# Will this change to a Trainium2 kernel pass its check?

The kernel runs 3 model parts in a row (switch, bloom560, glmedge) on the 8 cores of one Trainium2 chip. It is written with Tile and Bass and kept as a source tree under src/, which a build step joins into one file. The check builds it, runs it in the instruction-level simulator with the race detector on, and compares the outputs with a reference. The source before the change passes.

## The change

~~~diff
--- a/src/bloom560/attention.py
+++ b/src/bloom560/attention.py
@@ -1,16 +1,22 @@
+from src.bloom560.qkv import K, Q, TURNED, V, Projection
 from src.common.arena import BF
 from src.common.kernel import ACTF, ALU
 PHASES = ((0, 0), (1, 0), (0, 1), (1, 1))
 SLOTS = 4
-V = (slice(0, 128), slice(2, 130))
+ALL = (slice(0, 128), slice(2, 130))
 OWN = (slice(0, 64), slice(63, 127))
 SUM = (64, 127)
 class Phase:
-    def __init__(self, k, x, t):
-        self.k, self.x, self.t = k, x, t
+    def __init__(self, k, x, t, projections):
+        self.k, self.x, self.t, self.projections = k, x, t, projections
         self.h, self.c = PHASES[x]
         self.q, self.key = (k.a.qb2, k.a.kb2) if self.h else (k.a.qa2, k.a.ka2)
         self.tiles, self.keys = range(4 * self.c, 4 * self.c + 4), range(4 * self.c + 4)
+    def wait_for(self, *what):
+        for projection in self.projections[: self.c + 1]:
+            for m in what:
+                for counter, tick in projection.ticks[m]:
+                    counter.wait(self.k.nc.tensor, tick)
     def slot(self):
         s = self.t["s1"]
         self.t["s1"] += 1
@@ -20,6 +26,8 @@
         return s, self.k.a.bank(2 * (s % 2), 2)
     def score(self, i):
         k, a, nc = self.k, self.k.a, self.k.nc
+        if i == self.tiles[0]:
+            self.wait_for(Q, K)
         n, (s, out) = 128 * i + 128, self.slot()
         for x in range(0, n, 512):
             last = nc.tensor.matmul(out[:, x : min(n, x + 512)], self.q[:, 128 * i : 128 * i + 128], self.key[:, x : min(n, x + 512)], start=True, stop=True)
@@ -53,6 +61,7 @@
         lo = max(128 * j, 512 * c)
         n = 512 * c + 512 - lo
         if j == 0:
+            self.wait_for(TURNED)
             k.act.wait(nc.tensor, t["rows", self.x])
         if s >= 2:
             k.act.wait(nc.tensor, t["exp", s - 2])
@@ -74,7 +83,7 @@
         for i in range(first, 4 * c + 4):
             out = a.bank(6 + self.x % 2)[:, 128 * (i - 4 * c) : 128 * (i - 4 * c) + 128]
             p = a.pt2[:, s % SLOTS, 128 * (i - first) : 128 * (i - first) + 128]
-            last = nc.tensor.matmul(out, p, a.v2[:, j, V[self.h]], start=j == 0 and i == first, stop=i == j, skip_group_check=True)
+            last = nc.tensor.matmul(out, p, a.v2[:, j, ALL[self.h]], start=j == 0 and i == first, stop=i == j, skip_group_check=True)
         t["mix", s] = t["mixed", self.x] = k.pe(last)
     def finish(self):
         k, a, nc, v, dve, bank = self.k, self.k.a, self.k.nc, self.k.nc.vector, self.k.dve, 6 + self.x % 2
@@ -88,7 +97,7 @@
         k.pe.wait(nc.scalar, k.pe(last))
         mix = a.mix2[64 * self.h : 64 * self.h + 64, :, 64 * self.c : 64 * self.c + 64].rearrange("p s (b j) -> p b s j", b=2)
         self.t["sent", self.x] = k.act(nc.scalar.copy(mix, turned.rearrange("p (b s j) -> p b s j", b=2, s=8)))
-def beside(one, two):
+def beside(one, two, steps={}, tail=()):
     todo = [] if two is None else list(two.keys)
     behind = None
     for i in range(4):
@@ -100,26 +109,35 @@
             if behind is not None:
                 two.mix(behind)
             behind = j
+        if i in steps:
+            steps[i]()
     if one is not None:
         one.terms()
+    if tail:
+        tail[0]()
     if two is not None:
         two.mix(behind)
     if one is not None:
         one.rows()
+    if tail:
+        tail[1]()
     if two is not None:
         two.finish()
-def attention(k, project):
-    nc, t = k.nc, {"s1": 0, "s2": 0}
-    phases = [Phase(k, x, t) for x in range(4)]
-    def wait(ticks):
-        for counter, tick in ticks.values():
-            counter.wait(nc.tensor, tick)
-    wait(project(0))
-    beside(phases[0], None)
-    beside(phases[1], phases[0])
-    phases[1].slot(), phases[1].slot()
-    wait(project(1))
-    beside(phases[2], phases[1])
+def attention(k, loads):
+    t = {"s1": 0, "s2": 0}
+    one, two = Projection(k, 0, (0, 1, 3, 5)), Projection(k, 1, (3, 1, 6, 6))
+    phases = [Phase(k, x, t, (one, two)) for x in range(4)]
+    one.project(K)
+    one.project(Q)
+    one.project(V)
+    beside(phases[0], None, steps={3: one.turn})
+    def keys():
+        two.project(K, one.ticks[K])
+        k.pe.wait(k.nc.sync, k.pe.n)
+        loads()
+    beside(phases[1], phases[0], tail=(keys, lambda: two.project(Q, one.ticks[V])))
+    free = lambda: [(k.act, t["sent", 0])]
+    beside(phases[2], phases[1], steps={1: lambda: two.project(V, free()), 2: two.turn})
     beside(phases[3], phases[2])
     beside(None, phases[3])
 
--- a/src/bloom560/qkv.py
+++ b/src/bloom560/qkv.py
@@ -1,29 +1,32 @@
 from src.bloom560.config import KIN
 from src.common.arena import BF
 from src.common.kernel import ACTF, ALU, chain
-def project(k, c):
-    nc, a, pe, v, s = k.nc, k.a, k.pe, k.nc.vector, k.nc.scalar
-    z = (a.zall2_1 if c else a.zall2_0)[:].rearrange("p r k (b j) -> p k b r j", b=2)
-    cols, t = slice(512 * c, 512 * c + 512), {}
-    ticks = {}
-    for m in (1, 0, 2):
-        bank = a.bank(m)
-        ticks[m] = pe(chain(nc, bank.rearrange("p (b r j) -> p b r j", b=2, r=8), ((a.wqkv2[:, i, m, :], z[:, i, :, :, :]) for i in range(KIN))))
-        rows_a, rows_b = slice(0, 64), slice(64, 128)
-        pe.wait(s, ticks[m])
-        if m == 2:
-            vt_tick = k.act(s.activation(a.vt2[:, cols], bank, ACTF.Identity, bias=a.bias2[:, 2:3]))
-            continue
-        pe.wait(v, ticks[m])
-        tile_a, tile_b, bias, scale = (a.ka2, a.kb2, a.bias2[:, 1:2], 1.0) if m else (a.qa2, a.qb2, a.bias2[:, 0:1], 0.125)
-        first = a.bias2[rows_a, 1:2] if m else a.bias2[rows_a, 3:4]
-        t["kq"[m == 0] + "a"] = k.act, k.act(s.activation(tile_a[rows_a, cols], bank[rows_a, :], ACTF.Identity, bias=first, scale=scale))
-        t["kq"[m == 0] + "b"] = k.dve, k.dve(v.tensor_scalar(tile_b[rows_b, cols], bank[rows_b, :], bias[rows_b, :], scale, op0=ALU.add, op1=ALU.mult))
-    k.act.wait(nc.tensor, vt_tick)
-    vt = a.bank(3, dtype=BF)[:, 0:512]
-    for i in range(4):
-        last = nc.tensor.transpose(vt[:, 128 * i : 128 * i + 128], a.vt2[:, 512 * c + 128 * i : 512 * c + 128 * i + 128], a.ident[:])
-    pe.wait(s, pe(last))
-    t["v"] = k.act, k.act(s.copy(a.v2[:, 4 * c : 4 * c + 4, :].rearrange("p i (h e) -> p i h e", h=2)[:, :, :, 0:64], vt.rearrange("p (i h e) -> p i h e", i=4, h=2)))
-    return t
+Q, K, V, TURNED = range(4)
+class Projection:
+    def __init__(self, k, c, banks):
+        self.k, self.c, self.banks, self.ticks = k, c, banks, {}
+    def project(self, m, free=()):
+        k, a, c, nc, v, s = self.k, self.k.a, self.c, self.k.nc, self.k.nc.vector, self.k.nc.scalar
+        z = (a.zall2_1 if c else a.zall2_0)[:].rearrange("p r k (b j) -> p k b r j", b=2)
+        for counter, tick in free:
+            counter.wait(nc.tensor, tick)
+        cols, bank, head_a, head_b = slice(512 * c, 512 * c + 512), a.bank(self.banks[m]), slice(0, 64), slice(64, 128)
+        k.pe.wait(s, k.pe(chain(nc, bank.rearrange("p (b r j) -> p b r j", b=2, r=8), ((a.wqkv2[:, i, m, :], z[:, i, :, :, :]) for i in range(KIN)))))
+        if m == V:
+            self.ticks[V] = [(k.act, k.act(s.activation(a.vt2[:, cols], bank, ACTF.Identity, bias=a.bias2[:, 2:3])))]
+            return
+        k.pe.wait(v, k.pe.n)
+        tile_a, tile_b, scale, bias_a = (a.ka2, a.kb2, 1.0, a.bias2[:, 1:2]) if m == K else (a.qa2, a.qb2, 0.125, a.bias2[:, 3:4])
+        one = k.act(s.activation(tile_a[head_a, cols], bank[head_a, :], ACTF.Identity, bias=bias_a[head_a, :], scale=scale))
+        two = k.dve(v.tensor_scalar(tile_b[head_b, cols], bank[head_b, :], a.bias2[head_b, m : m + 1], scale, op0=ALU.add, op1=ALU.mult))
+        self.ticks[m] = [(k.act, one), (k.dve, two)]
+    def turn(self):
+        k, a, c, nc = self.k, self.k.a, self.c, self.k.nc
+        k.act.wait(nc.tensor, self.ticks[V][0][1])
+        vt = a.bank(self.banks[TURNED], dtype=BF)[:, 0:512]
+        for i in range(4):
+            last = nc.tensor.transpose(vt[:, 128 * i : 128 * i + 128], a.vt2[:, 512 * c + 128 * i : 512 * c + 128 * i + 128], a.ident[:])
+        k.pe.wait(nc.scalar, k.pe(last))
+        out = a.v2[:, 4 * c : 4 * c + 4, :].rearrange("p i (h e) -> p i h e", h=2)[:, :, :, 0:64]
+        self.ticks[TURNED] = [(k.act, k.act(nc.scalar.copy(out, vt.rearrange("p (i h e) -> p i h e", i=4, h=2))))]
 
--- a/src/bloom560/sections.py
+++ b/src/bloom560/sections.py
@@ -1,4 +1,4 @@
-from src.bloom560 import attention, front, load, mlp, outproj, prepare, qkv
+from src.bloom560 import attention, front, load, mlp, outproj, prepare
 from src.common.norm import LN_EXP
 from src.common.order import finished, section
 from src.common.warm import warm
@@ -19,7 +19,6 @@
         finished(k, k.dve, "z2t")
         prepare.pad(k)
 def attend(k):
-    nc = k.nc
     with section(
         k, "bloom_attention",
         pe="ps ident wqkv2 zall2_0 zall2_1 vt2 qa2 qb2 ka2 kb2 cc2 future pt2 v2 nat2 zeros",
@@ -28,25 +27,21 @@
         pool="strip3 odd3",
     ):
         glm_front.constants(k)
-        def project(c):
-            ticks = qkv.project(k, c)
-            if c:
-                k.pe.wait(nc.sync, k.pe.n)
-                load.load_up(k, (2, 7))
-                load.load_row_biases(k)
-                load.load_down(k, range(2, 5))
-            return ticks
-        warm(k, 3, 20)
-        attention.attention(k, project)
+        def loads():
+            load.load_up(k, (2, 7))
+            load.load_row_biases(k)
+            load.load_down(k, range(2, 6))
+        warm(k, 3, 16)
+        attention.attention(k, loads)
 def feed(k):
     nc = k.nc
     with section(
         k, "bloom_mlp",
         pe="ps zeros ones brow2 ident y0b got2 wo2 z3 h3t hid2 y1b odd3h " + " ".join(f"wu2_{i} wd2_{i}" for i in range(8)),
         act="ps mv2 shift2 z3 h3t gm2f bm2f hid2 cols y1b r3",
-        dve="ps st2 mv2 shift2 z3 h3t gm2f bm2f y1b junk3 r3 odd3 odd3r odd3h x4own strip3 own3 g3 g3f w3g w3u",
+        dve="ps st2 mv2 shift2 z3 h3t gm2f bm2f y1b junk3 r3 odd3 odd3r odd3h strip3 own3 g3 g3f w3g w3u",
     ):
-        late = load.load_down(k, (5, 6, 7))
+        late = load.load_down(k, (6, 7))
         gain = glm_load.load_gain(k)
         warm(k, 2, 12)
         ticks = outproj.project(k)
@@ -58,7 +53,10 @@
         k.pe.wait(nc.sync, k.pe.n)
         glm_load.load_down(k)
         nc.scalar.preload_act_table_set(LN_EXP)
-        glm_mlp.fold(k, loaded)
+        glm_mlp.fold(k, loaded, "gate", range(8))
+        glm_mlp.fold(k, loaded, "up", range(4))
         done = mlp.down(k, gelu, late)
         glm_front.turn(k, *glm_front.round_rows(k, done))
+        finished(k, k.dve, "x4own")
+        glm_mlp.fold(k, loaded, "up", range(4, 8))
 
--- a/src/common/exchange.py
+++ b/src/common/exchange.py
@@ -8,10 +8,14 @@
             inc = cc.remote_dma_broadcast_einops(out, in_, remote_sem=sem, local_sem=cc.sems[-1], **pattern)
             cc.wait_inc(sem, inc, acquire=[out])
             cc.wait_inc(cc.sems[-1], k.nc.gpsimd.remote_dma_broadcast_local_sem_inc, acquire_for_writing=[in_], block_collective=True)
-def to_rank0(k, tile, every, place, store):
+def on_rank0(k, work):
+    for arm in k.tc.SwitchCoreId([mybir.EngineType.SP], n=128):
+        if arm.logical % 8 == 0:
+            work()
+def to_rank0(k, tile, every, place):
     tc = k.tc
     with tc.collective(replica_groups=CORES, shared_outs=[every], sems=1, stream="outputs") as cc:
-        for arm in tc.SwitchCoreId([mybir.EngineType.Pool, mybir.EngineType.SP], n=128):
+        for arm in tc.SwitchCoreId([mybir.EngineType.Pool], n=128):
             rank = arm.logical % 8
             if rank:
                 peer = get_cc_xor_peer_info(arm.logical, rank, node_id_4=arm.node_id_4)
@@ -21,23 +25,23 @@
             cc.wait_entry_barrier(synchronizes=[])
             masks = [get_cc_xor_peer_info(arm.logical ^ r, r, node_id_4=arm.node_id_4).peer_dma_mask for r in range(1, 8)]
             cc.wait_inc(cc.sems[0], sum(mask.bit_count() for mask in masks), acquire=[every])
-            store()
 def rows_to_rank0(k, tile, every, out):
     sync, n = k.nc.sync, tile.shape[1]
     through_hbm = every is None
-    every = every if every is not None else k.nc.dram_tensor(f"{tile.display_name}_all", [8, 128, n], BF)
+    every = k.nc.dram_tensor(f"{tile.display_name}_all", [8, 128, n], BF) if through_hbm else every
     rows = out[:, :].rearrange("(b r j) f -> b j r f", b=4, r=8)
     def store():
         for b in range(4):
             sync.dma_start(out=rows[b, :, 0, :], in_=tile[32 * b : 32 * b + 32, :])
             part = every[1:, 32 * b : 32 * b + 32, :].rearrange("r j f -> j r f") if through_hbm else every[32 * b : 32 * b + 32, 1:, :]
             sync.dma_start(out=rows[b, :, 1:, :], in_=part)
-    place = (lambda rank: every[rank, :, :]) if through_hbm else (lambda rank: every[:, rank, :])
-    to_rank0(k, tile, every[:, :, :], place, store)
+    to_rank0(k, tile, every[:, :, :], (lambda rank: every[rank, :, :]) if through_hbm else (lambda rank: every[:, rank, :]))
+    return store
 def columns_to_rank0(k, tile, every, out):
     n = tile.shape[1]
     def store():
         k.nc.sync.dma_start(out=out[:, 0:n], in_=tile[:])
         k.nc.sync.dma_start(out=out[:, n:], in_=every[:, 1:, :].rearrange("p r f -> p (r f)"))
-    to_rank0(k, tile, every[:], lambda rank: every[:, rank, :], store)
+    to_rank0(k, tile, every[:], lambda rank: every[:, rank, :])
+    on_rank0(k, store)
 
--- a/src/glmedge/mlp.py
+++ b/src/glmedge/mlp.py
@@ -1,20 +1,21 @@
 from src.common.kernel import ACTF, ALU
 from src.glmedge.config import FT, KT
 BANKS = (0, 1, 2, 7)
-def fold(k, loaded):
+def fold(k, loaded, name, tiles):
     a, v, dve = k.a, k.nc.vector, k.dve
-    for ticket in loaded["g"]:
+    if "g" in loaded:
+        for ticket in loaded.pop("g"):
+            v.wait_ge(*ticket)
+        dve.wait(v, dve(v.tensor_copy(a.g3f[:], a.g3[:])))
+    for ticket in loaded.pop(name, ()):
         v.wait_ge(*ticket)
-    dve.wait(v, dve(v.tensor_copy(a.g3f[:], a.g3[:])))
-    for w, name in ((a.w3g, "gate"), (a.w3u, "up")):
-        for ticket in loaded[name]:
-            v.wait_ge(*ticket)
-        for t in range(KT):
-            last = v.tensor_scalar_mul(w[:, 0, t, :], w[:, 0, t, :], a.g3f[:, 0, t : t + 1])
-        dve.wait(v, dve(last))
-        for t in range(KT):
-            last = v.scalar_tensor_tensor(w[:, 0, t, :], w[:, 1, t, :], a.g3f[:, 1, t : t + 1], w[:, 0, t, :], op0=ALU.mult, op1=ALU.add)
-        dve(last)
+    w = a.w3g if name == "gate" else a.w3u
+    for t in tiles:
+        last = v.tensor_scalar_mul(w[:, 0, t, :], w[:, 0, t, :], a.g3f[:, 0, t : t + 1])
+    dve.wait(v, dve(last))
+    for t in tiles:
+        last = v.scalar_tensor_tensor(w[:, 0, t, :], w[:, 1, t, :], a.g3f[:, 1, t : t + 1], w[:, 0, t, :], op0=ALU.mult, op1=ALU.add)
+    dve(last)
 def gate_up(k):
     nc, a, pe, v, s, dve, act = k.nc, k.a, k.pe, k.nc.vector, k.nc.scalar, k.dve, k.act
     hid = a.hid3[:].rearrange("p m t -> p (m t)")
--- a/src/schedule.py
+++ b/src/schedule.py
@@ -1,5 +1,5 @@
 from src.bloom560 import sections as bloom
-from src.common.exchange import columns_to_rank0, exchange, rows_to_rank0
+from src.common.exchange import columns_to_rank0, exchange, on_rank0, rows_to_rank0
 from src.glmedge import sections as glm
 from src.switch import sections as switch
 HEADS, ROWS = "R p S t -> S p R t", "R (S j) a f -> S (R j) a f"
@@ -16,10 +16,11 @@
         exchange(k, [(out[:], a.z2t[:, c, :, :]) for c, out in enumerate((a.zall2_0, a.zall2_1))], repeat="R p k t -> S p R k t")
         bloom.attend(k)
         exchange(k, [(a.got2[:], a.mix2[:])], rearrange=HEADS)
-        rows_to_rank0(k, a.y0b, None, k.outs[0])
+        store_y0 = rows_to_rank0(k, a.y0b, None, k.outs[0])
         bloom.feed(k)
         exchange(k, [(a.x4[:], a.x4own[:])], repeat="R p k m -> S p R k m")
-        rows_to_rank0(k, a.y1b, a.y1all, k.outs[1])
+        store_y1 = rows_to_rank0(k, a.y1b, a.y1all, k.outs[1])
+        on_rank0(k, lambda: (store_y0(), store_y1()))
         glm.feed(k)
         exchange(k, [(a.parts3[:], a.part3[:])], rearrange="R p S f -> S p R f")
         glm.finish(k)
~~~

## Review

The diff moves the bloom attention loads, makes feed in src/bloom560/sections.py load fewer down tiles, and takes x4own out of bloom_mlp's dve list to finish it earlier. Starting from that hunk: which tiles does each section in the old source declare per engine, and where do the loads stand?

~~~text
$ cat -n src/bloom560/sections.py | sed -n '1,66p'
1	from src.bloom560 import attention, front, load, mlp, outproj, prepare, qkv
2	from src.common.norm import LN_EXP
3	from src.common.order import finished, section
4	from src.common.warm import warm
5	from src.glmedge import front as glm_front
6	from src.glmedge import load as glm_load
7	from src.glmedge import mlp as glm_mlp
8	from src.switch import combine
9	def begin(k):
10	    with section(
11	        k, "bloom_norm",
12	        pe="ps comb back_in ident z2 vrows wraw2 ba2 wext2 bx2 zeros",
13	        act="ps y0b mv2 z2t",
14	        dve="ps y0b st2 mv2 z2 cols bias2 qa2 qb2 ka2 kb2 v2",
15	    ):
16	        prepare.biases(k)
17	        warm(k, 6, 6)
18	        front.norm(k, *combine.combine(k))
19	        finished(k, k.dve, "z2t")
20	        prepare.pad(k)
21	def attend(k):
22	    nc = k.nc
23	    with section(
24	        k, "bloom_attention",
25	        pe="ps ident wqkv2 zall2_0 zall2_1 vt2 qa2 qb2 ka2 kb2 cc2 future pt2 v2 nat2 zeros",
26	        act="ps bias2 qa2 ka2 qb2 vt2 v2 slr2 pt2 mix2",
27	        dve="ps bias2 qb2 kb2 alibi2 negm2 slr2 cc2 rec2 nat2",
28	        pool="strip3 odd3",
29	    ):
30	        glm_front.constants(k)
31	        def project(c):
32	            ticks = qkv.project(k, c)
33	            if c:
34	                k.pe.wait(nc.sync, k.pe.n)
35	                load.load_up(k, (2, 7))
36	                load.load_row_biases(k)
37	                load.load_down(k, range(2, 5))
38	            return ticks
39	        warm(k, 3, 20)
40	        attention.attention(k, project)
41	def feed(k):
42	    nc = k.nc
43	    with section(
44	        k, "bloom_mlp",
45	        pe="ps zeros ones brow2 ident y0b got2 wo2 z3 h3t hid2 y1b odd3h " + " ".join(f"wu2_{i} wd2_{i}" for i in range(8)),
46	        act="ps mv2 shift2 z3 h3t gm2f bm2f hid2 cols y1b r3",
47	        dve="ps st2 mv2 shift2 z3 h3t gm2f bm2f y1b junk3 r3 odd3 odd3r odd3h x4own strip3 own3 g3 g3f w3g w3u",
48	    ):
49	        late = load.load_down(k, (5, 6, 7))
50	        gain = glm_load.load_gain(k)
51	        warm(k, 2, 12)
52	        ticks = outproj.project(k)
53	        k.pe.wait(nc.sync, ticks[1])
54	        loaded = glm_load.load_gate_up(k) | {"g": gain}
55	        ready = outproj.norm(k, ticks)
56	        glm_front.own_rows(k)
57	        gelu = mlp.up(k, ready)
58	        k.pe.wait(nc.sync, k.pe.n)
59	        glm_load.load_down(k)
60	        nc.scalar.preload_act_table_set(LN_EXP)
61	        glm_mlp.fold(k, loaded)
62	        done = mlp.down(k, gelu, late)
63	        glm_front.turn(k, *glm_front.round_rows(k, done))
~~~

Lines 33 to 37 load up and down tiles behind both projections, and line 49 loads wd2_5 only in feed; the diff moves loads after the second K projection alone and adds wd2_5. Where are the tiles named in the two sections placed in memory?

~~~text
$ grep -rnE 'wqkv2|zall2_|wd2_|wu2_|w3g|w3u|w3d|x4own|vt2|brow2|y0b|y1all|y1b|g3f|got2|z2t' src
src/bloom560/sections.py:13:        act="ps y0b mv2 z2t",
src/bloom560/sections.py:14:        dve="ps y0b st2 mv2 z2 cols bias2 qa2 qb2 ka2 kb2 v2",
src/bloom560/sections.py:19:        finished(k, k.dve, "z2t")
src/bloom560/sections.py:25:        pe="ps ident wqkv2 zall2_0 zall2_1 vt2 qa2 qb2 ka2 kb2 cc2 future pt2 v2 nat2 zeros",
src/bloom560/sections.py:26:        act="ps bias2 qa2 ka2 qb2 vt2 v2 slr2 pt2 mix2",
src/bloom560/sections.py:45:        pe="ps zeros ones brow2 ident y0b got2 wo2 z3 h3t hid2 y1b odd3h " + " ".join(f"wu2_{i} wd2_{i}" for i in range(8)),
src/bloom560/sections.py:46:        act="ps mv2 shift2 z3 h3t gm2f bm2f hid2 cols y1b r3",
src/bloom560/sections.py:47:        dve="ps st2 mv2 shift2 z3 h3t gm2f bm2f y1b junk3 r3 odd3 odd3r odd3h x4own strip3 own3 g3 g3f w3g w3u",
src/bloom560/mlp.py:16:                w = getattr(a, f"wu2_{t}")
src/bloom560/mlp.py:32:            w = getattr(a, f"wd2_{m // 4}")
src/bloom560/front.py:7:    one = dve(v.bn_stats(out=a.st2[:, 0, :], in_=a.y0b[:, 0:256]))
src/bloom560/front.py:9:    v.bn_stats(out=a.st2[:, 1, :], in_=a.y0b[:, 256:768])
src/bloom560/front.py:15:    dve.wait(nc.tensor, dve(v.tensor_scalar(a.z2[:], a.y0b[:], a.mv2[:, 0:1], a.mv2[:, 1:2], op0=ALU.subtract, op1=ALU.mult)))
src/bloom560/front.py:21:        out = a.z2t[:, :, 3 * i : 3 * i + 3, :].rearrange("p c k j -> p k c j")
src/bloom560/plan.py:3:    **{f"wd2_{c}": (WD2 + 8192 * c, [4, 1024], BF) for c in range(8)},
src/bloom560/plan.py:4:    **{f"wu2_{c}": (WU2 + 8192 * c, [4096], BF) for c in range(8)},
src/bloom560/plan.py:6:    **stack(WQ2, ("wraw2", [3, 6, 128], BF), ("wqkv2", [6, 3, 128], BF), end=A0),
src/bloom560/plan.py:11:        ("y0b", [768], BF), ("z2", [768], BF), ("z2t", [2, 6, 64], BF), ("qa2", [1024], BF), ("ka2", [1024], BF), ("qb2", [1024], BF), ("kb2", [1024], BF),
src/bloom560/plan.py:12:        ("vt2", [1024], BF), ("v2", [8, 130], BF), ("pt2", [4, 512], BF), ("nat2", [4, 64], BF), end=A0 + 22_016,
src/bloom560/plan.py:14:    **stack(A0 + 22_016, ("zall2_0", [8, 6, 64], BF), ("zall2_1", [8, 6, 64], BF), ("mix2", [8, 128], BF), ("got2", [8, 128], BF)),
src/bloom560/plan.py:16:    **stack(A0 + 38_944, ("y1b", [1024], BF), ("brow2", [2, 1024], BF), end=A0 + 45_088),
src/bloom560/outproj.py:6:    return k.nc.tensor.matmul(k.a.ps[:, lo : lo + 512], k.a.ones[0:1, :], k.a.brow2[0:1, i, lo : lo + 512], start=start, stop=False, skip_group_check=True)
src/bloom560/outproj.py:12:        nc.tensor.matmul(a.ps[:, lo:hi], a.ident[:], a.y0b[:, at : at + hi - lo], start=False, stop=False, skip_group_check=True)
src/bloom560/outproj.py:16:            last = nc.tensor.matmul(a.ps[:, lo:hi], a.got2[:, r, :], a.wo2[:, r, lo:hi], start=False, stop=r == 7, skip_group_check=True)
src/bloom560/prepare.py:43:            out = a.wqkv2[0:43, t - 1, :, :]
src/bloom560/prepare.py:46:            scaled = act(s.activation(a.wqkv2[:, t, :, :], a.wraw2[:, :, t, :], ACTF.Copy, scale=a.ga2f[:, t : t + 1]))
src/bloom560/load.py:28:        tile = getattr(k.a, f"wu2_{c}")
src/bloom560/load.py:32:    tiles = {c: getattr(k.a, f"wd2_{c}") for c in chunks}
src/bloom560/load.py:36:        k.stream.load(k.a.brow2, k.a.brow2[0:1, i, :], k.ins[f"bloom560_{name}"][:].unsqueeze(0))
src/bloom560/qkv.py:6:    z = (a.zall2_1 if c else a.zall2_0)[:].rearrange("p r k (b j) -> p k b r j", b=2)
src/bloom560/qkv.py:11:        ticks[m] = pe(chain(nc, bank.rearrange("p (b r j) -> p b r j", b=2, r=8), ((a.wqkv2[:, i, m, :], z[:, i, :, :, :]) for i in range(KIN))))
src/bloom560/qkv.py:15:            vt_tick = k.act(s.activation(a.vt2[:, cols], bank, ACTF.Identity, bias=a.bias2[:, 2:3]))
src/bloom560/qkv.py:25:        last = nc.tensor.transpose(vt[:, 128 * i : 128 * i + 128], a.vt2[:, 512 * c + 128 * i : 512 * c + 128 * i + 128], a.ident[:])
src/switch/sections.py:87:        act="ps gm1f hc relu1 eo back wraw2 ga2f wqkv2",
src/switch/sections.py:88:        dve="ps gm1f hc relu1 hid1 eo back alibi2 slope2 slr2 counti ga2 gx2 gm2 bm2 ga2f gx2f gm2f bm2f wqkv2 wext2",
src/switch/combine.py:10:    first = k.dve(nc.vector.tensor_copy(a.y0b[:, 0:512], a.ps[:, 0:512]))
src/switch/combine.py:12:    return (k.dve, first), (k.act, k.act(nc.scalar.copy(a.y0b[:, 512:768], a.ps[:, 512:768])))
src/schedule.py:16:        exchange(k, [(out[:], a.z2t[:, c, :, :]) for c, out in enumerate((a.zall2_0, a.zall2_1))], repeat="R p k t -> S p R k t")
src/schedule.py:18:        exchange(k, [(a.got2[:], a.mix2[:])], rearrange=HEADS)
src/schedule.py:19:        rows_to_rank0(k, a.y0b, None, k.outs[0])
(60 lines in all)
~~~

The grep showed wd2_ and wu2_ placed by offsets WD2 and WU2 in src/bloom560/plan.py lines 3 to 4, wqkv2 in a stack at WQ2 on line 6, and others in stacks at A0 + 22,016 and A0 + 38,944. It was cut at 40 of 60 lines. Which bytes do these tiles hold and who shares them?

~~~text
$ cat -n src/bloom560/plan.py | sed -n '1,40p'
1	from src.common.arena import A0, BF, F32, W0, WD2, WO2, WQ2, WU2, stack
2	PLAN = {
3	    **{f"wd2_{c}": (WD2 + 8192 * c, [4, 1024], BF) for c in range(8)},
4	    **{f"wu2_{c}": (WU2 + 8192 * c, [4096], BF) for c in range(8)},
5	    **stack(WO2, ("wo2", [8, 1024], BF)),
6	    **stack(WQ2, ("wraw2", [3, 6, 128], BF), ("wqkv2", [6, 3, 128], BF), end=A0),
7	    **stack(WU2 + 16_384, ("wext2", [3, 6, 128], BF), end=WU2 + 21_504),
8	    **stack(W0 + 57_344, ("alibi2", [2, 1024], F32), end=WU2),
9	    **stack(
10	        A0,
11	        ("y0b", [768], BF), ("z2", [768], BF), ("z2t", [2, 6, 64], BF), ("qa2", [1024], BF), ("ka2", [1024], BF), ("qb2", [1024], BF), ("kb2", [1024], BF),
12	        ("vt2", [1024], BF), ("v2", [8, 130], BF), ("pt2", [4, 512], BF), ("nat2", [4, 64], BF), end=A0 + 22_016,
13	    ),
14	    **stack(A0 + 22_016, ("zall2_0", [8, 6, 64], BF), ("zall2_1", [8, 6, 64], BF), ("mix2", [8, 128], BF), ("got2", [8, 128], BF)),
15	    **stack(A0 + 22_016, ("hid2", [32, 128], BF), ("h3t", [8, 128], BF), ("z3", [1024], BF)),
16	    **stack(A0 + 38_944, ("y1b", [1024], BF), ("brow2", [2, 1024], BF), end=A0 + 45_088),
17	    **stack(
18	        A0 + 47_136,
19	        ("slope2", [2], BF), ("ga2", [6], BF), ("ba2", [6], BF), ("gx2", [6], BF), ("bx2", [6], BF), ("ga2f", [6], F32), ("gx2f", [6], F32),
20	        ("gm2", [8], BF), ("bm2", [8], BF), ("gm2f", [8], F32), ("bm2f", [8], F32), ("slr2", [2, 8], F32), ("negm2", [2, 8], F32),
21	        ("cc2", [2, 8, 2], BF), ("rec2", [8], F32), ("bias2", [4], F32), ("st2", [4, 6], F32), ("mv2", [2], F32), ("shift2", [1], F32), end=A0 + 48_160,
22	    ),
23	}
~~~

Lines 3 to 16 place wd2_5 at WD2 plus 40,960, over 8,192 bytes, and alibi2 at W0 plus 57,344. Line 1 takes WD2, W0, WU2, WQ2 and A0 from src/common/arena.py. What values do these have, and does wd2_5 lie over alibi2, wqkv2 or another tile?

~~~text
$ cat -n src/common/arena.py | sed -n '1,70p'
1	from concourse import mybir
2	BF, F32, I32 = mybir.dt.bfloat16, mybir.dt.float32, mybir.dt.int32
3	SIZE = {BF: 2, F32: 4, I32: 4}
4	BYTES = 210_944
5	W0 = 0
6	WD2, WU2, WO2, WQ2 = 0, 65_536, 131_072, 147_456
7	A0 = 158_208
8	C0 = 206_848
9	def nbytes(free, dtype):
10	    n = SIZE[dtype]
11	    for x in free:
12	        n *= x
13	    return n
14	class Arena:
15	    def __init__(self, tc, *plans):
16	        nc = tc.nc
17	        nc.alloc_sbuf_tensor("arena", [128, BYTES], mybir.dt.uint8)
18	        base = nc.sbuf_base - BYTES
19	        self.plan = {}
20	        for plan in plans:
21	            for name, (offset, free, dtype) in plan.items():
22	                assert name not in self.plan and offset % 32 == 0 and offset + nbytes(free, dtype) <= BYTES, name
23	                self.plan[name] = (offset, free, dtype)
24	                setattr(self, name, nc.alloc_sbuf_tensor_at(name, [128, *free], dtype, offset=base + offset))
25	        self.ps = nc.alloc_psum_tensor("ps", [128, 4096], F32)
26	    def bank(self, b, n=1, dtype=F32):
27	        view = self.ps[:, 512 * b : 512 * (b + n)]
28	        return view if dtype == F32 else view.bitcast(dtype)
29	def stack(base, *items, end=BYTES):
30	    plan, at = {}, base
31	    for name, free, dtype in items:
32	        plan[name] = (at, free, dtype)
33	        at += -(-nbytes(free, dtype) // 32) * 32
34	    assert at <= end, (items[-1][0], at, end)
35	    return plan
~~~

The values give wd2_5 as bytes 40,960 to 49,152 and alibi2 as 57,344 to 65,536, which are apart. Lines 16 to 25 place each plan in one arena, so other plans may share them. The diff's fold writes w3g and w3u: where does src/glmedge/plan.py put its tiles?

~~~text
$ cat -n src/glmedge/plan.py | sed -n '1,40p'
1	from src.common.arena import A0, BF, F32, WO2, WU2, stack
2	PLAN = {
3	    **stack(WO2, ("w3g", [2, 8, 768], BF), ("w3u", [2, 8, 768], BF), end=A0 + 22_016),
4	    **stack(WU2, ("wd3", [6, 2048], BF)),
5	    **stack(A0 + 22_016, ("part3", [8, 256], BF), ("parts3", [8, 256], BF)),
6	    **stack(WU2 + 24_576, ("y2all", [8, 256], BF), ("y1all", [8, 1024], BF)),
7	    **stack(A0 + 30_208, ("hid3", [6, 128], BF), ("gate3", [768], F32), ("y2b", [256], BF), ("junk3", [512], BF), ("x4own", [8, 16], BF), end=A0 + 38_400),
8	    **stack(A0 + 45_088, ("x4", [8, 8, 16], BF)),
9	    **stack(
10	        A0 + 38_400,
11	        ("own3", [128], BF), ("odd3", [16], BF), ("odd3r", [16], F32), ("odd3h", [2, 16], BF), ("r3", [2], F32), ("g3", [2, 8], BF), ("g3f", [2, 8], F32),
12	        end=A0 + 38_944,
13	    ),
14	    **stack(A0 + 48_160, ("strip3", [240], BF)),
15	}
~~~

Line 3 spans w3u over bytes 155,648 to 180,224: WO2 131,072 plus 24,576, over 24,576. y0b is first at A0, 158,208 to 159,744, inside w3u. The diff defers store_y0 until after bloom.feed. What queue did the old store use, and what guards it, in src/common/exchange.py?

~~~text
$ cat -n src/common/exchange.py | sed -n '1,50p'
1	from concourse import mybir
2	from concourse.replica_groups import get_cc_xor_peer_info
3	from src.common.arena import BF
4	from src.common.kernel import CORES
5	def exchange(k, parts, **pattern):
6	    with k.tc.collective(replica_groups=CORES, shared_outs=[out for out, _ in parts], sems=len(parts) + 1) as cc:
7	        for (out, in_), sem in zip(parts, cc.sems):
8	            inc = cc.remote_dma_broadcast_einops(out, in_, remote_sem=sem, local_sem=cc.sems[-1], **pattern)
9	            cc.wait_inc(sem, inc, acquire=[out])
10	            cc.wait_inc(cc.sems[-1], k.nc.gpsimd.remote_dma_broadcast_local_sem_inc, acquire_for_writing=[in_], block_collective=True)
11	def to_rank0(k, tile, every, place, store):
12	    tc = k.tc
13	    with tc.collective(replica_groups=CORES, shared_outs=[every], sems=1, stream="outputs") as cc:
14	        for arm in tc.SwitchCoreId([mybir.EngineType.Pool, mybir.EngineType.SP], n=128):
15	            rank = arm.logical % 8
16	            if rank:
17	                peer = get_cc_xor_peer_info(arm.logical, rank, node_id_4=arm.node_id_4)
18	                route = dict(pid=peer.peer_pid, routing_id=peer.peer_routing_id, dma_engine_mask=peer.peer_dma_mask)
19	                cc.remote_dma(place(rank), tile[:], remote_sem=cc.sems[0], **route)
20	                continue
21	            cc.wait_entry_barrier(synchronizes=[])
22	            masks = [get_cc_xor_peer_info(arm.logical ^ r, r, node_id_4=arm.node_id_4).peer_dma_mask for r in range(1, 8)]
23	            cc.wait_inc(cc.sems[0], sum(mask.bit_count() for mask in masks), acquire=[every])
24	            store()
25	def rows_to_rank0(k, tile, every, out):
26	    sync, n = k.nc.sync, tile.shape[1]
27	    through_hbm = every is None
28	    every = every if every is not None else k.nc.dram_tensor(f"{tile.display_name}_all", [8, 128, n], BF)
29	    rows = out[:, :].rearrange("(b r j) f -> b j r f", b=4, r=8)
30	    def store():
31	        for b in range(4):
32	            sync.dma_start(out=rows[b, :, 0, :], in_=tile[32 * b : 32 * b + 32, :])
33	            part = every[1:, 32 * b : 32 * b + 32, :].rearrange("r j f -> j r f") if through_hbm else every[32 * b : 32 * b + 32, 1:, :]
34	            sync.dma_start(out=rows[b, :, 1:, :], in_=part)
35	    place = (lambda rank: every[rank, :, :]) if through_hbm else (lambda rank: every[:, rank, :])
36	    to_rank0(k, tile, every[:, :, :], place, store)
37	def columns_to_rank0(k, tile, every, out):
38	    n = tile.shape[1]
39	    def store():
40	        k.nc.sync.dma_start(out=out[:, 0:n], in_=tile[:])
41	        k.nc.sync.dma_start(out=out[:, n:], in_=every[:, 1:, :].rearrange("p r f -> p (r f)"))
42	    to_rank0(k, tile, every[:], lambda rank: every[:, rank, :], store)
~~~

Feed calls load_gate_up on line 54, which the diff leaves as it is, and src/common/order.py supplies section and finished by the import in sections.py line 3. Which lines issue the load of w3u, and where do section, finished and the stream stand?

~~~text
$ grep -rnE 'def |w3u|w3g|dma_start|release|acquire|claim|tile_|yield|with ' src/common
src/common/norm.py:3:def rstd(nc, out, var, eps):
src/common/norm.py:6:def mean_square(nc, engine, junk, x, n, out):
src/common/norm.py:12:def ln_stats(nc, stats, mv, chunks, eps):
src/common/warm.py:1:def warm(k, bank, n):
src/common/arena.py:9:def nbytes(free, dtype):
src/common/arena.py:15:    def __init__(self, tc, *plans):
src/common/arena.py:26:    def bank(self, b, n=1, dtype=F32):
src/common/arena.py:29:def stack(base, *items, end=BYTES):
src/common/stream.py:3:    def __init__(self, tc):
src/common/stream.py:7:    def reset(self):
src/common/stream.py:9:    def load(self, tensor, out, in_):
src/common/stream.py:15:        self.queue.dma_start(out=out, in_=in_).then_inc(sem, 16)
src/common/stream.py:19:def landed(engine, *tickets):
src/common/order.py:3:    def __init__(self, tc, name, engine):
src/common/order.py:6:    def __call__(self, ins, by=1):
src/common/order.py:10:    def wait(self, engine, tick):
src/common/order.py:14:    def reset(self):
src/common/order.py:16:def finished(k, counter, *names):
src/common/order.py:19:def section(k, name, **uses):
src/common/order.py:25:    with k.tc.tile_critical(name=name, done=done):
src/common/order.py:26:        yield
src/common/constants.py:18:def build(k):
src/common/constants.py:20:    def ramp(tile, fill, compare, pattern, base=0, step=1):
src/common/constants.py:39:def build_rows(k, late):
src/common/columns.py:7:def direct(k, tile, name, n, first=0, rows=128):
src/common/columns.py:10:def load_turned(k):
src/common/columns.py:13:def turn(k, out):
src/common/columns.py:15:def turned(a, name, i=0):
src/common/exchange.py:5:def exchange(k, parts, **pattern):
src/common/exchange.py:6:    with k.tc.collective(replica_groups=CORES, shared_outs=[out for out, _ in parts], sems=len(parts) + 1) as cc:
src/common/exchange.py:9:            cc.wait_inc(sem, inc, acquire=[out])
src/common/exchange.py:10:            cc.wait_inc(cc.sems[-1], k.nc.gpsimd.remote_dma_broadcast_local_sem_inc, acquire_for_writing=[in_], block_collective=True)
src/common/exchange.py:11:def to_rank0(k, tile, every, place, store):
src/common/exchange.py:13:    with tc.collective(replica_groups=CORES, shared_outs=[every], sems=1, stream="outputs") as cc:
src/common/exchange.py:23:            cc.wait_inc(cc.sems[0], sum(mask.bit_count() for mask in masks), acquire=[every])
src/common/exchange.py:25:def rows_to_rank0(k, tile, every, out):
src/common/exchange.py:30:    def store():
src/common/exchange.py:32:            sync.dma_start(out=rows[b, :, 0, :], in_=tile[32 * b : 32 * b + 32, :])
src/common/exchange.py:34:            sync.dma_start(out=rows[b, :, 1:, :], in_=part)
src/common/exchange.py:37:def columns_to_rank0(k, tile, every, out):
(47 lines in all)
~~~

Lines 30 to 34 read y0b on the sync queue inside store, and old line 24 called it before feed. The grep gave no load of w3u in src/common; only stream.py line 15 there starts a load DMA. What does load_gate_up in src/glmedge/load.py write?

~~~text
$ cat -n src/glmedge/load.py | sed -n '1,50p'
1	def load_gain(k):
2	    st, a, g = k.stream, k.a, k.ins["glmedge_g_m"]
3	    return [st.load(a.g3, a.g3[:, h, :], g[1024 * h : 1024 * h + 1024].rearrange("(p k) -> p k", p=128)) for h in range(2)]
4	def load_gate_up(k):
5	    st, a, got = k.stream, k.a, {}
6	    for name, tile in (("gate", a.w3g), ("up", a.w3u)):
7	        w = k.ins[f"glmedge_w_{name}"][:, :].rearrange("(h p k) f -> h p k f", h=2, p=128)
8	        got[name] = [st.load(tile, tile[:, h, :, :], w[h, :, :, :]) for h in range(2)]
9	    return got
10	def load_down(k):
11	    w = k.ins["glmedge_w_down"][:, :].rearrange("(k p) f -> p k f", p=128)
12	    for i in range(0, 6, 2):
13	        k.stream.load(k.a.wd3, k.a.wd3[:, i : i + 2, :], w[:, i : i + 2, :])
~~~

The grep placed section at src/common/order.py line 19, with tile_critical at line 25, and finished at line 16. The deferred read of y0b stands after section bloom_mlp, so which tiles does section hand over to the outer ordering, and from which list?

~~~text
$ cat -n src/common/order.py | sed -n '1,40p'
1	from contextlib import contextmanager
2	class Counter:
3	    def __init__(self, tc, name, engine):
4	        self.sem, self.engine, self.n = tc.alloc_semaphore(name), engine, 0
5	        self.seen = {}
6	    def __call__(self, ins, by=1):
7	        ins.then_inc(self.sem, by)
8	        self.n += by
9	        return self.n
10	    def wait(self, engine, tick):
11	        if tick > self.seen.get(engine, 0):
12	            engine.wait_ge(self.sem, tick)
13	            self.seen[engine] = tick
14	    def reset(self):
15	        self.n, self.seen = 0, {}
16	def finished(k, counter, *names):
17	    k.early.setdefault((counter.sem, counter.n), []).extend(getattr(k.a, x)[:] for x in names)
18	@contextmanager
19	def section(k, name, **uses):
20	    counters = dict(pe=k.pe, act=k.act, dve=k.dve, pool=k.pool)
21	    for c in counters.values():
22	        c.reset()
23	    k.stream.reset()
24	    k.early, done = {}, {}
25	    with k.tc.tile_critical(name=name, done=done):
26	        yield
27	        for which, names in uses.items():
28	            c = counters[which]
29	            assert c.n, (name, which)
30	            done.setdefault((c.sem, c.n), []).extend(getattr(k.a, x)[:] for x in names.split())
31	        for key, tensors in (*k.early.items(), *k.stream.done.items()):
32	            done.setdefault(key, []).extend(tensors)
~~~

Lines 6 to 8 of load.py load both halves of w3u, and sections.py line 54 runs it inside feed. order.py lines 27 to 32 release tiles by list. A deferred read of y0b would meet w3u bytes; how do the libraries treat a read of bytes that another tensor wrote last?

~~~text
$ grep -rnE 'another tensor|different tensor|other tensor|last writ(er|ten)|uninitiali[sz]ed|stale|overwritten by|aliased|overlapping (tensor|alloc)|written by' lib/concourse
(library or docs, not printed)
~~~

The grep left open how foreign bytes count. The diff also spreads projections over PSUM banks 0, 1, 3, 5, 6. Which banks do attention's phases hold then, and what guards them?

~~~text
$ cat -n src/bloom560/attention.py | sed -n '7,86p'
7	SUM = (64, 127)
8	class Phase:
9	    def __init__(self, k, x, t):
10	        self.k, self.x, self.t = k, x, t
11	        self.h, self.c = PHASES[x]
12	        self.q, self.key = (k.a.qb2, k.a.kb2) if self.h else (k.a.qa2, k.a.ka2)
13	        self.tiles, self.keys = range(4 * self.c, 4 * self.c + 4), range(4 * self.c + 4)
14	    def slot(self):
15	        s = self.t["s1"]
16	        self.t["s1"] += 1
17	        if ("read", s - 2) in self.t:
18	            counter, tick = self.t["read", s - 2]
19	            counter.wait(self.k.nc.tensor, tick)
20	        return s, self.k.a.bank(2 * (s % 2), 2)
21	    def score(self, i):
22	        k, a, nc = self.k, self.k.a, self.k.nc
23	        n, (s, out) = 128 * i + 128, self.slot()
24	        for x in range(0, n, 512):
25	            last = nc.tensor.matmul(out[:, x : min(n, x + 512)], self.q[:, 128 * i : 128 * i + 128], self.key[:, x : min(n, x + 512)], start=True, stop=True)
26	        k.pe.wait(nc.vector, k.pe(last))
27	        self.t["read", s] = k.dve, k.dve(nc.vector.tensor_tensor_reduce(
28	            out=out[:, 0:n], in0=out[:, 0:n], in1=a.alibi2[:, self.h, 1024 - n : 1024], scale=-1.0, scalar=3.0e38,
29	            op0=ALU.add, op1=ALU.min, accum_out=a.negm2[:, self.h, i : i + 1],
30	        ))
31	    def terms(self):
32	        a, v, h, dve = self.k.a, self.k.nc.vector, self.h, self.k.dve
33	        own = slice(self.tiles[0], self.tiles[-1] + 1)
34	        dve.wait(v, dve.n)
35	        dve.wait(v, dve(v.tensor_tensor(a.negm2[:, h, own], a.negm2[:, h, own], a.slr2[:, h, own], op=ALU.subtract)))
36	        dve.wait(v, dve(v.tensor_copy(a.cc2[:, h, own, 0], a.negm2[:, h, own])))
37	        self.t["terms", self.x] = dve(v.tensor_tensor(a.cc2[:, h, own, 1], a.negm2[:, h, own], a.cc2[:, h, own, 0], op=ALU.subtract))
38	    def rows(self):
39	        k, a, nc = self.k, self.k.a, self.k.nc
40	        k.dve.wait(nc.tensor, self.t["terms", self.x])
41	        s, out = self.slot()
42	        for i in self.tiles:
43	            last = nc.tensor.matmul(out[0:2, 128 * (i % 4) : 128 * (i % 4) + 128], a.cc2[:, self.h, i, :], a.ident[:], start=True, stop=True)
44	        k.pe.wait(nc.scalar, k.pe(last))
45	        at = 0 if self.h else 64
46	        tick = k.act(nc.scalar.copy(self.q[at : at + 2, 512 * self.c : 512 * self.c + 512], out[0:2, 0:512]))
47	        self.t["read", s] = k.act, tick
48	        self.t["rows", self.x] = tick
49	    def weigh(self, j):
50	        k, a, nc, t, c = self.k, self.k.a, self.k.nc, self.t, self.c
51	        s = t["s2"]
52	        t["s2"] += 1
53	        lo = max(128 * j, 512 * c)
54	        n = 512 * c + 512 - lo
55	        if j == 0:
56	            k.act.wait(nc.tensor, t["rows", self.x])
57	        if s >= 2:
58	            k.act.wait(nc.tensor, t["exp", s - 2])
59	        out, diagonal = a.bank(4 + s % 2)[:, 0:n], 128 * j >= 512 * c
60	        last = nc.tensor.matmul(out, self.key[:, 128 * j : 128 * j + 128], self.q[:, lo : lo + n], start=True, stop=not diagonal)
61	        if diagonal:
62	            last = nc.tensor.matmul(out[:, 0:128], a.ident[:], a.future[:], start=False, stop=True)
63	        k.pe.wait(nc.scalar, k.pe(last))
64	        if s >= SLOTS:
65	            k.pe.wait(nc.scalar, t["mix", s - SLOTS])
66	        t["exp", s] = k.act(nc.scalar.activation(a.pt2[:, s % SLOTS, 0:n], out, ACTF.Exp, bias=a.slr2[:, self.h, j : j + 1]))
67	        self.t[self.x, j] = s
68	    def mix(self, j):
69	        k, a, nc, t, c = self.k, self.k.a, self.k.nc, self.t, self.c
70	        s, first = t[self.x, j], max(j, 4 * c)
71	        if j == 0 and self.x >= 2:
72	            k.act.wait(nc.tensor, t["sent", self.x - 2])
73	        k.act.wait(nc.tensor, t["exp", s])
74	        for i in range(first, 4 * c + 4):
75	            out = a.bank(6 + self.x % 2)[:, 128 * (i - 4 * c) : 128 * (i - 4 * c) + 128]
76	            p = a.pt2[:, s % SLOTS, 128 * (i - first) : 128 * (i - first) + 128]
77	            last = nc.tensor.matmul(out, p, a.v2[:, j, V[self.h]], start=j == 0 and i == first, stop=i == j, skip_group_check=True)
78	        t["mix", s] = t["mixed", self.x] = k.pe(last)
79	    def finish(self):
80	        k, a, nc, v, dve, bank = self.k, self.k.a, self.k.nc, self.k.nc.vector, self.k.dve, 6 + self.x % 2
81	        out = a.bank(bank).rearrange("p (u e) -> p u e", u=4)
82	        k.pe.wait(v, self.t["mixed", self.x])
83	        dve.wait(v, dve(v.reciprocal(a.rec2[:, 0:4], out[:, :, SUM[self.h]])))
84	        dve.wait(nc.tensor, dve(v.tensor_tensor(a.nat2[:], out[:, :, OWN[self.h]], a.rec2[:, 0:4].unsqueeze(2).broadcast_to([128, 4, 64]), op=ALU.mult)))
85	        turned = a.bank(bank, dtype=BF)[0:64, 0:512]
86	        for u in range(4):
~~~

Phase 0 and 1 scores span 512 columns at most, so banks 0 and 2; wait_for(Q, K) follows the reads of banks 0, 1, 3. sent at 0 and TURNED guard bank 6, TURNED bank 5. Still open: which earlier tiles lie at W0 or WD2, under wd2_5?

~~~text
$ grep -rnE 'W0|WD2|load_down\(|PLAN = ' src
src/bloom560/sections.py:37:                load.load_down(k, range(2, 5))
src/bloom560/sections.py:49:        late = load.load_down(k, (5, 6, 7))
src/bloom560/sections.py:59:        glm_load.load_down(k)
src/bloom560/plan.py:1:from src.common.arena import A0, BF, F32, W0, WD2, WO2, WQ2, WU2, stack
src/bloom560/plan.py:2:PLAN = {
src/bloom560/plan.py:3:    **{f"wd2_{c}": (WD2 + 8192 * c, [4, 1024], BF) for c in range(8)},
src/bloom560/plan.py:8:    **stack(W0 + 57_344, ("alibi2", [2, 1024], F32), end=WU2),
src/bloom560/load.py:30:def load_down(k, chunks):
src/switch/sections.py:99:        bloom_load.load_down(k, range(2))
src/switch/plan.py:1:from src.common.arena import A0, BF, F32, I32, WD2, WU2, stack
src/switch/plan.py:3:E0 = WD2
src/switch/plan.py:5:PLAN = {
src/common/arena.py:5:W0 = 0
src/common/arena.py:6:WD2, WU2, WO2, WQ2 = 0, 65_536, 131_072, 147_456
src/common/constants.py:4:PLAN = stack(
src/glmedge/plan.py:2:PLAN = {
src/glmedge/load.py:10:def load_down(k):
~~~

The grep showed switch tiles also start at WD2 (src/switch/plan.py lines 1 and 3), but not which of them reach bytes 40,960 to 49,152, so the wd2_5 question stays open. Another question is whether the check reports the late read of y0b as a bad read.

## Verdict

1. The change defers store_y0 from rows_to_rank0, before bloom.feed, to on_rank0 after bloom.feed and the x4 exchange. Its DMA still reads y0b in SBUF on rank 0 (old exchange.py line 32).
2. Memory: y0b starts at A0 = 158,208 and spans 768 * 2 = 1,536 bytes, to 159,744 (bloom560/plan.py line 11). w3u follows w3g: 131,072 + 24,576 = 155,648, to 180,224 (glmedge/plan.py line 3). w3u covers all of y0b.
3. Before, line 24 of exchange.py issued the store ahead of feed. Inside feed, sections.py line 54 loads w3u (glmedge/load.py lines 6 to 8), behind the wait of line 53. Now the store is issued after that load and fold. No wait restores y0b; an ordering wait only makes the read of w3u certain. This weighs most: the bytes are now another tensor's.
4. y1b, at A0 + 38,944, overlaps no glmedge plan tile, and y1all none of y1b: that deferral is harmless in memory.
5. PSUM: wait_for(Q, K), the free ticks, TURNED and sent at 0 cover banks 0, 1, 3, 5 and 6 against attention.py lines 14 to 20, 59 and 75.
6. wd2_5 (40,960 to 49,152) misses alibi2 (57,344 to 65,536). Switch tiles at WD2 were not read, so that hazard is open, weighed lower. The new SP switch's order is also open.
7. Likely result: rank 0 reads w3u as y0b, a bad read.

Forecast: bad read.

## The check

~~~text
tile_stack_switch_bloom560_glmedge.py: 38 modules, 1520 lines
E   concourse.bass_interp.WorkerFailure: Worker process crashed during simulation: 1 (exit code 1)
E   Worker 1 raised RuntimeError: Attempt to read data for sbuf tensor timed_kernel/y0b_191 (id: 104) accessed memory that's potentially conflicting with
E     - timed_kernel/w3u_231 (debug: Some(OpDebugInfo(OpDebugInfoData { op_name: None, tensorizer_id: None, filename: Some("tile_stack_switch_bloom560_glmedge.py"), lineno: Some(27), bass_funcname: Some("common_arena__Arena.__init__"), kernel_name: Some("test_tile_stack_switch_bloom560_glmedge:timed_kernel"), 
E    [len(self.mem_ids) = 163]
E   caused by RuntimeError: in instruction I-3091: OpDebugInfo(OpDebugInfoData { op_name: None, tensorizer_id: None, filename: Some("tile_stack_switch_bloom560_glmedge.py"), lineno: Some(155), bass_funcname: Some("common_exchange__rows_to_rank0.<locals>.store"), kernel_name: Some("test_tile_stack_switch_bloom560_glmedge:timed_kernel"), 
1 failed
~~~

## Finding the cause

The message names a read of y0b_191 in rows_to_rank0's store, bytes last written as w3u_231, so the late store is the cause. A cure could send the own rows before feed and defer the rest. Which lines of lib/concourse/tile.py define wait_inc and SwitchCoreId?

~~~text
$ grep -rnE 'def (wait_inc|SwitchCoreId|wait_entry_barrier|tile_critical|collective|remote_dma)\b' lib/concourse/tile.py
(library or docs, not printed)
~~~

Two SP stores now hang on the deferred call. The present text of src/common/exchange.py is needed to see where own rows and gathered rows are split: which lines of rows_to_rank0 and to_rank0 would a patch touch?

~~~text
$ cat -n src/common/exchange.py | sed -n '10,48p'
10	            cc.wait_inc(cc.sems[-1], k.nc.gpsimd.remote_dma_broadcast_local_sem_inc, acquire_for_writing=[in_], block_collective=True)
11	def on_rank0(k, work):
12	    for arm in k.tc.SwitchCoreId([mybir.EngineType.SP], n=128):
13	        if arm.logical % 8 == 0:
14	            work()
15	def to_rank0(k, tile, every, place):
16	    tc = k.tc
17	    with tc.collective(replica_groups=CORES, shared_outs=[every], sems=1, stream="outputs") as cc:
18	        for arm in tc.SwitchCoreId([mybir.EngineType.Pool], n=128):
19	            rank = arm.logical % 8
20	            if rank:
21	                peer = get_cc_xor_peer_info(arm.logical, rank, node_id_4=arm.node_id_4)
22	                route = dict(pid=peer.peer_pid, routing_id=peer.peer_routing_id, dma_engine_mask=peer.peer_dma_mask)
23	                cc.remote_dma(place(rank), tile[:], remote_sem=cc.sems[0], **route)
24	                continue
25	            cc.wait_entry_barrier(synchronizes=[])
26	            masks = [get_cc_xor_peer_info(arm.logical ^ r, r, node_id_4=arm.node_id_4).peer_dma_mask for r in range(1, 8)]
27	            cc.wait_inc(cc.sems[0], sum(mask.bit_count() for mask in masks), acquire=[every])
28	def rows_to_rank0(k, tile, every, out):
29	    sync, n = k.nc.sync, tile.shape[1]
30	    through_hbm = every is None
31	    every = k.nc.dram_tensor(f"{tile.display_name}_all", [8, 128, n], BF) if through_hbm else every
32	    rows = out[:, :].rearrange("(b r j) f -> b j r f", b=4, r=8)
33	    def store():
34	        for b in range(4):
35	            sync.dma_start(out=rows[b, :, 0, :], in_=tile[32 * b : 32 * b + 32, :])
36	            part = every[1:, 32 * b : 32 * b + 32, :].rearrange("r j f -> j r f") if through_hbm else every[32 * b : 32 * b + 32, 1:, :]
37	            sync.dma_start(out=rows[b, :, 1:, :], in_=part)
38	    to_rank0(k, tile, every[:, :, :], (lambda rank: every[rank, :, :]) if through_hbm else (lambda rank: every[:, rank, :]))
39	    return store
40	def columns_to_rank0(k, tile, every, out):
41	    n = tile.shape[1]
42	    def store():
43	        k.nc.sync.dma_start(out=out[:, 0:n], in_=tile[:])
44	        k.nc.sync.dma_start(out=out[:, n:], in_=every[:, 1:, :].rearrange("p r f -> p (r f)"))
45	    to_rank0(k, tile, every[:], lambda rank: every[:, rank, :])
46	    on_rank0(k, store)
~~~

Lines 33 to 37 hold the own rows and the gathered rows in one store; lines 34 to 37 would be split. The grep placed wait_inc at line 727 of lib/concourse/tile.py. Which instructions does its docstring let wait for the arrivals?

~~~text
$ cat -n lib/concourse/tile.py | sed -n '727,800p'
(library or docs, not printed)
~~~

The same grep put SwitchCoreId at line 2623 of lib/concourse/tile.py. An early call of on_rank0 adds one more SP switch. What does the definition say of instructions inside an arm?

~~~text
$ cat -n lib/concourse/tile.py | sed -n '2623,2700p'
(library or docs, not printed)
~~~

The patch would call the own-rows store before or after the y0 gather. The order of exchanges, sections and stores as it stands now in src/schedule.py matters for it: what lies between rows_to_rank0 for y0b and the call of on_rank0?

~~~text
$ cat -n src/schedule.py | sed -n '1,40p'
1	from src.bloom560 import sections as bloom
2	from src.common.exchange import columns_to_rank0, exchange, on_rank0, rows_to_rank0
3	from src.glmedge import sections as glm
4	from src.switch import sections as switch
5	HEADS, ROWS = "R p S t -> S p R t", "R (S j) a f -> S (R j) a f"
6	def run(k):
7	    a = k.a
8	    with k.tc.manual_schedule():
9	        switch.attend(k)
10	        exchange(k, [(a.got1[:], a.mix1[:])], rearrange=HEADS)
11	        switch.dispatch(k)
12	        exchange(k, [(a.sent_in[:], a.sent[:])], rearrange=ROWS, sizes=dict(j=16))
13	        switch.expert(k)
14	        exchange(k, [(a.back_in[:], a.back[:])], rearrange=ROWS, sizes=dict(j=16))
15	        bloom.begin(k)
16	        exchange(k, [(out[:], a.z2t[:, c, :, :]) for c, out in enumerate((a.zall2_0, a.zall2_1))], repeat="R p k t -> S p R k t")
17	        bloom.attend(k)
18	        exchange(k, [(a.got2[:], a.mix2[:])], rearrange=HEADS)
19	        store_y0 = rows_to_rank0(k, a.y0b, None, k.outs[0])
20	        bloom.feed(k)
21	        exchange(k, [(a.x4[:], a.x4own[:])], repeat="R p k m -> S p R k m")
22	        store_y1 = rows_to_rank0(k, a.y1b, a.y1all, k.outs[1])
23	        on_rank0(k, lambda: (store_y0(), store_y1()))
24	        glm.feed(k)
25	        exchange(k, [(a.parts3[:], a.part3[:])], rearrange="R p S f -> S p R f")
26	        glm.finish(k)
27	        columns_to_rank0(k, a.y2b, a.y2all, k.outs[2])
~~~

Line 27 of src/common/exchange.py acquires every, not y0b. schedule.py lines 19 to 23 defer both stores. Does sending the own rows before the gather, with the gathered rows still deferred, let the check pass?

The check names worker 1, core 0: the store of rows_to_rank0 reads y0b_191 and finds bytes last written through w3u_231. y0b takes arena bytes 158,208 to 159,744 and w3u takes 155,648 to 180,224. load_gate_up, called in bloom.feed, writes w3u there. Before the change, store ran inside to_rank0, ahead of feed. The change's src/schedule.py lines 19 and 23 keep the whole store until after bloom.feed and the x4 exchange, so src/common/exchange.py line 35 reads w3u. The gathered rows in HBM can wait that long; the own rows in y0b cannot. The patch sends own rows on SP before the gather, without a wait for arrivals, and leaves the gathered rows deferred.

~~~diff
--- a/src/common/exchange.py
+++ b/src/common/exchange.py
@@ -33,10 +33,13 @@
     def store():
         for b in range(4):
             sync.dma_start(out=rows[b, :, 0, :], in_=tile[32 * b : 32 * b + 32, :])
+    def store_rest():
+        for b in range(4):
             part = every[1:, 32 * b : 32 * b + 32, :].rearrange("r j f -> j r f") if through_hbm else every[32 * b : 32 * b + 32, 1:, :]
             sync.dma_start(out=rows[b, :, 1:, :], in_=part)
+    on_rank0(k, store)
     to_rank0(k, tile, every[:, :, :], (lambda rank: every[rank, :, :]) if through_hbm else (lambda rank: every[:, rank, :]))
-    return store
+    return store_rest
 def columns_to_rank0(k, tile, every, out):
     n = tile.shape[1]
     def store():
~~~

The check likely passes: the own rows of y0b are read before feed loads w3u, and the gathered rows are read from HBM after feed. The main doubt is an error later in the run that the crash on core 0 hid, such as one in the deferred reads.

~~~text
tile_stack_switch_bloom560_glmedge.py: 38 modules, 1523 lines
Relative error of output 0 in the simulator: 4.050e-03
Relative error of output 1 in the simulator: 6.750e-03
Relative error of output 2 in the simulator: 8.001e-03
1 passed
~~~

The fix was run again with one part left out at a time (lines of the changed kernel):
- src/common/exchange.py:36: needed; without it: E   NameError: name 'store_rest' is not defined
- src/common/exchange.py:38: needed; without it: E   AssertionError: relative error 3.533294e-01 > 2e-2 in output 0
- src/common/exchange.py:39: needed; without it: E   concourse.bass_interp.WorkerFailure: Worker process crashed during simulation: 1 (exit code 1)

## Why

In the changed kernel, src/schedule.py takes store_y0 from rows_to_rank0 and calls it after bloom.feed. Its own-row DMAs on the sync queue read y0b, arena bytes 158,208 to 159,744, inside w3u, bytes 155,648 to 180,224; load_gate_up loads w3u within bloom.feed. Worker 1, core 0, raised in rows_to_rank0's store: the read of y0b_191 potentially conflicted with w3u_231. The patch in src/common/exchange.py issues the own-row store before to_rank0 and returns a store of the gathered rows alone; that run passed. With line 39's part left out, worker 1 crashed again, though the printed line names no tile. The runs do not tell w3u's load from its fold as the last writer.

In these runs, the own-row store of y0b held when issued before bloom.feed, which loads w3u over those bytes, and failed when issued after it.

Read before the verdict: src/bloom560/sections.py:1-66, src/bloom560/plan.py:1-40, src/common/arena.py:1-70, src/glmedge/plan.py:1-40, src/common/exchange.py:1-50, src/glmedge/load.py:1-50, src/common/order.py:1-40, src/bloom560/attention.py:7-86.
